# Will this change to a Trainium2 kernel pass its check?

The kernel runs 3 model parts in a row (eva02, sana, gemma270) on the 8 cores of one Trainium2 chip. It is written with Tile and Bass and kept as a source tree under src/, which a build step joins into one file. The check builds it, runs it in the instruction-level simulator with the race detector on, and compares the outputs with a reference. The source before the change passes.

## The change

~~~diff
--- a/src/common/outputs.py
+++ b/src/common/outputs.py
@@ -11,7 +11,6 @@
         for _ in ex.on_first(self.name, self.rows[:, :], announce=first <= 128 < last):
             if first < 128:
                 nc.gpsimd.dma_start(out=self.out[0:128, :], in_=self.tile[:, 0:self.width])
-            if last > 128:
-                a = max(first, 128)
-                nc.gpsimd.dma_start(out=self.out[a:last, :], in_=self.rows[a:last, :])
+            for a in range(max(first, 128), last, 128):
+                nc.gpsimd.dma_start(out=self.out[a:a + 128, :], in_=self.rows[a:a + 128, :])
 
--- a/src/eva02/config.py
+++ b/src/eva02/config.py
@@ -6,6 +6,7 @@
     return 128 if k < HIDDEN_TILES - 1 else 64
 def chunk(j):
     return slice(j * CHUNK, j * CHUNK + CHUNK)
+PARTS = ((slice(0, 512), 2), (slice(512, 896), 3), (slice(896, 1024), 6))
 def half(ch):
     return slice(ch * 512, ch * 512 + 512)
 
--- a/src/eva02/hidden.py
+++ b/src/eva02/hidden.py
@@ -1,7 +1,7 @@
 from src.common.ops import ADD, FN, MULT, SUB
 from src.common.turn import Turner
 from src.common.warm import spin
-from src.eva02.config import EPS, HIDDEN_TILES, half, width
+from src.eva02.config import EPS, HIDDEN_TILES, PARTS, half, width
 from src.gemma270 import cache
 def scalars(env, s, t):
     nc, m = env.nc, (env.norms["e_h"], env.norms["e_p"])
@@ -28,18 +28,21 @@
         w = width(k)
         tiles.append((hid[:, k * 128:k * 128 + w], h[k], v("e_g_hid", k)[0:w], v("e_b_hid", k)[0:w], t["hidT"][0:w, tile, k, :]))
     return Turner(nc, s, env.arena, env.consts.ident, tiles, banks, free, lanes)
-def product(env, s, t, tile, k, ch, w, bank, first):
-    p = width(k)
-    return env.nc.tensor.matmul(env.arena.bank(bank), t["hidT"][0:p, tile, k, :], w[0:p, k % 3, half(ch)], start=first and k == 0, stop=k == 10)
+def product(env, s, t, tile, k, cols, w, bank, first):
+    p, n = width(k), cols.stop - cols.start
+    return env.nc.tensor.matmul(env.arena.bank(bank)[:, 0:n], t["hidT"][0:p, tile, k, :], w[0:p, k % 3, cols], start=first and k == 0, stop=k == 10)
+def open_own(env, part):
+    cols, bank = part
+    return env.rows.open(env.consts.ones, env.arena.bank(bank)[:, 0:cols.stop - cols.start], "e_b_down", cols)
 def down_partner(env, s, t):
     nc, ar = env.nc, env.arena
     keys = cache.turn_keys(env, s, t, 0, [4, 5, 6, 7], lanes=(s.act, s.dve))
     m, ready = scalars(env, s, t)
-    for ch in range(2):
-        v = env.rows.open(env.consts.ones, ar.bank(2 + ch), "e_b_down", half(ch))
+    for part in PARTS[0:2]:
+        v = open_own(env, part)
     s.hold(s.pe, s.pe.sig(v), ar.pairs[1])
     s.reads(env.rows.tile)
-    spin(nc, s, ar, 0, env.consts.ident, t["h2T"][:].rearrange("p a b -> p (a b)")[:, 0:512], 5, [])
+    spin(nc, s, ar, 0, env.consts.ident, t["h2T"][:].rearrange("p a b -> p (a b)")[:, 0:512], 8, [])
     par = turned(env, s, t, 1, m[1], ready[1], [4, 5], keys, (s.act, s.dve))
     par.pair(0)
     par.pair(1)
@@ -53,7 +56,7 @@
                 env.stream.lift("stats", s, s.pe, s.pe.n)
         s.pe.wait(*par.got[k])
         for ch in range(2):
-            v = product(env, s, t, 1, k, ch, loads[-1][1], ch, True)
+            v = product(env, s, t, 1, k, half(ch), loads[-1][1], ch, True)
             if k == 10:
                 last[ch] = s.pe.sig(v)
         if k in (0, 2, 4, 6):
@@ -70,25 +73,26 @@
     s.reads(env.consts.half, env.vec_a.cols)
     return loads
 def down_own(env, s, t, loads, keys):
-    last = {}
-    for ch in range(2):
+    last = []
+    open_own(env, PARTS[2])
+    for cols, bank in PARTS:
         for k in range(HIDDEN_TILES):
-            v = product(env, s, t, 0, k, ch, loads[k // 3][1], 2 + ch, False)
+            v = product(env, s, t, 0, k, cols, loads[k // 3][1], bank, False)
             if k == 10:
-                last[ch] = s.pe.sig(v)
+                last.append(s.pe.sig(v))
             elif k % 4 == 1 and keys.left:
                 keys.group()
                 if k == 9:
                     env.stream.lift("part", s, s.pe, s.pe.n)
     for n, _ in loads:
-        env.stream.give(s, n, last[1])
+        env.stream.give(s, n, last[-1])
     s.uses(t["hidT"])
     return last
 def add_partner(env, s, t):
     return s.dve.sig(env.nc.vector.tensor_tensor(out=t["x2"][:], in0=t["x2"][:], in1=t["part_in"][:], op=ADD))
-def residual(env, s, t, last, ch, ready):
-    c5 = half(ch)
-    s.dve.wait(s.pe, last[ch])
+def residual(env, s, t, last, i, ready):
+    cols, bank = PARTS[i]
+    s.dve.wait(s.pe, last[i])
     s.dve.wait(s.dve, ready)
-    return s.dve.sig(env.nc.vector.tensor_tensor(out=t["y"][:, c5], in0=t["x2"][:, c5], in1=env.arena.bank(2 + ch), op=ADD))
+    return s.dve.sig(env.nc.vector.tensor_tensor(out=t["y"][:, cols], in0=t["x2"][:, cols], in1=env.arena.bank(bank)[:, 0:cols.stop - cols.start], op=ADD))
 
--- a/src/sana/enter.py
+++ b/src/sana/enter.py
@@ -2,6 +2,7 @@
 from src.common.ops import FN
 from src.common.turn import Turner
 from src.common.warm import spin
+from src.eva02.config import PARTS
 from src.eva02.hidden import add_partner, down_own, residual
 from src.gemma270 import cache, hand
 from src.sana.config import EPS, HALF, HEADS
@@ -11,9 +12,10 @@
     a = residual(env, s, t, last, 0, x2)
     norm.chunk(x[:, 0:512], (s.dve, a))
     norm.chunk(x[:, 0:128])
-    b = residual(env, s, t, last, 1, x2)
+    for i in (1, 2):
+        b = residual(env, s, t, last, i, x2)
+        norm.chunk(x[:, PARTS[i][0]], (s.dve, b))
     s.hold(s.dve, b, x)
-    norm.chunk(x[:, 512:1024], (s.dve, b))
     norm.finish()
     for n in range(2):
         env.rows.open(env.consts.ones, ar.bank(n)[:, 0:HALF], "s_b_k", slice(n * HALF, n * HALF + HALF))
@@ -75,7 +77,7 @@
     nc = env.nc
     x2 = add_partner(env, s, t)
     last = down_own(env, s, t, loads, cache.Keys(env, s, t, 1, [4, 5], lanes=(s.act,)))
-    s.pool.wait(s.pe, last[1])
+    s.pool.wait(s.pe, last[-1])
     s.pool.sig(nc.gpsimd.memset(t["vv"][:, :, :, 32:33], 1.0))
     s.pool.sig(nc.gpsimd.memset(t["bd"][:], 0.0))
     hand.prepare(env, s, t)
--- a/src/schedule.py
+++ b/src/schedule.py
@@ -53,14 +53,17 @@
         up = sana_layer.attention_section(env, t, ex)
         y0.send(ex)
         ex.to_partner(("h2_s", t["h2T_s_par"][:], t["h2T_s"][:]))
+        y0.store(ex, 0, 512)
         down = sana_layer.up_section(env, t, ex, up)
         ex.to_partner(("part_s", t["part_s_in"][:], t["part_s"][:]))
+        y0.store(ex, 512, 640)
         sana_layer.down_section(env, t, ex, down)
         y1.send(ex)
         y1.store(ex, 0, 128)
-        y0.store(ex, 0, 1024)
+        y0.store(ex, 640, 1024)
         gemma_layer.attention_section(env, t, ex)
-        y1.store(ex, 128, 1024)
+        y1.store(ex, 128, 512)
         gemma_layer.mlp_section(env, t, ex)
+        y1.store(ex, 512, 1024)
         gemma_layer.final_section(env, t, outs[2])
 
~~~

## Review

The change splits the own down product into three column parts, with the third part on bank 6, and spreads output stores over several points of the schedule. Which engines, tiles and banks do the present functions in src/eva02/hidden.py use, and in what order?

~~~text
$ cat -n src/eva02/hidden.py | sed -n '1,80p'
1	from src.common.ops import ADD, FN, MULT, SUB
2	from src.common.turn import Turner
3	from src.common.warm import spin
4	from src.eva02.config import EPS, HIDDEN_TILES, half, width
5	from src.gemma270 import cache
6	def scalars(env, s, t):
7	    nc, m = env.nc, (env.norms["e_h"], env.norms["e_p"])
8	    s.dve.sig(nc.vector.tensor_copy(t["stat_all"][:, 0], t["stat"][:]))
9	    n = s.dve.sig(nc.vector.tensor_copy(t["stat_all"][:, 1], t["stat_par"][:]))
10	    s.dve.wait(s.dve, n)
11	    flat, ready = t["stat_all"][:].rearrange("p a b c -> p (a b) c"), []
12	    for i in (1, 0):
13	        src = flat[:, 1:3] if i else flat[:, 0:4:3]
14	        n = s.dve.sig(nc.vector.bn_aggr(out=m[i]["mv"][:], in_=src))
15	        s.act.wait(s.dve, n)
16	        ready.append(s.act.sig(nc.scalar.activation(out=m[i]["rs"][:], in_=m[i]["mv"][:, 1:2], func=FN.Abs_reciprocal_sqrt, bias=env.consts.eps[EPS], scale=1.0)))
17	    s.uses(*(x for y in m for x in (y["mv"], y["rs"])), t["stat_all"], t["stat_par"], t["stat"])
18	    s.reads(env.consts.small)
19	    return m, ready[::-1]
20	def turned(env, s, t, tile, m, ready, banks, free, lanes):
21	    nc, v, hid, h = env.nc, env.vec_a, t["hid"][:, tile], []
22	    s.dve.wait(s.act, ready)
23	    for a, b in ((0, 256), (256, 768), (768, 1344)):
24	        n = s.dve.sig(nc.vector.tensor_scalar(out=hid[:, a:b], in0=hid[:, a:b], scalar1=m["mv"][:, 0:1], scalar2=m["rs"][:], op0=SUB, op1=MULT))
25	        h += [(s.dve, n)] * ((b - a + 127) // 128)
26	    tiles = []
27	    for k in range(HIDDEN_TILES):
28	        w = width(k)
29	        tiles.append((hid[:, k * 128:k * 128 + w], h[k], v("e_g_hid", k)[0:w], v("e_b_hid", k)[0:w], t["hidT"][0:w, tile, k, :]))
30	    return Turner(nc, s, env.arena, env.consts.ident, tiles, banks, free, lanes)
31	def product(env, s, t, tile, k, ch, w, bank, first):
32	    p = width(k)
33	    return env.nc.tensor.matmul(env.arena.bank(bank), t["hidT"][0:p, tile, k, :], w[0:p, k % 3, half(ch)], start=first and k == 0, stop=k == 10)
34	def down_partner(env, s, t):
35	    nc, ar = env.nc, env.arena
36	    keys = cache.turn_keys(env, s, t, 0, [4, 5, 6, 7], lanes=(s.act, s.dve))
37	    m, ready = scalars(env, s, t)
38	    for ch in range(2):
39	        v = env.rows.open(env.consts.ones, ar.bank(2 + ch), "e_b_down", half(ch))
40	    s.hold(s.pe, s.pe.sig(v), ar.pairs[1])
41	    s.reads(env.rows.tile)
42	    spin(nc, s, ar, 0, env.consts.ident, t["h2T"][:].rearrange("p a b -> p (a b)")[:, 0:512], 5, [])
43	    par = turned(env, s, t, 1, m[1], ready[1], [4, 5], keys, (s.act, s.dve))
44	    par.pair(0)
45	    par.pair(1)
46	    spin(nc, s, ar, 0, env.consts.ident, t["h2T"][:].rearrange("p a b -> p (a b)")[:, 0:512], 2, [])
47	    own = turned(env, s, t, 0, m[0], ready[0], [6, 7], keys, (s.act, s.dve))
48	    loads, last = [], {}
49	    for k in range(HIDDEN_TILES):
50	        if k % 3 == 0:
51	            loads.append(env.stream.take(s))
52	            if k == 0:
53	                env.stream.lift("stats", s, s.pe, s.pe.n)
54	        s.pe.wait(*par.got[k])
55	        for ch in range(2):
56	            v = product(env, s, t, 1, k, ch, loads[-1][1], ch, True)
57	            if k == 10:
58	                last[ch] = s.pe.sig(v)
59	        if k in (0, 2, 4, 6):
60	            par.pair(k // 2 + 2)
61	        elif k < 10:
62	            own.pair({1: 0, 3: 1, 5: 2, 7: 3, 8: 4, 9: 5}[k])
63	    s.act.wait(s.pe, last[0])
64	    s.hold(s.act, s.act.sig(nc.scalar.copy(t["part_out"][:, 0:512], ar.bank(0))), t["part_out"], ar.pairs[0])
65	    s.dve.wait(s.pe, last[1])
66	    s.hold(s.dve, s.dve.sig(nc.vector.tensor_copy(t["part_out"][:, 512:1024], ar.bank(1))), t["part_out"], ar.pairs[0])
67	    s.hold_all(par.got[-3:], ar.pairs[2])
68	    s.hold_all(own.got[-3:], ar.pairs[3], t["hidT"])
69	    s.hold(s.pe, last[1], t["hid"], t["h2T"])
70	    s.reads(env.consts.half, env.vec_a.cols)
71	    return loads
72	def down_own(env, s, t, loads, keys):
73	    last = {}
74	    for ch in range(2):
75	        for k in range(HIDDEN_TILES):
76	            v = product(env, s, t, 0, k, ch, loads[k // 3][1], 2 + ch, False)
77	            if k == 10:
78	                last[ch] = s.pe.sig(v)
79	            elif k % 4 == 1 and keys.left:
80	                keys.group()
~~~

The lines show own transposes on banks 6 and 7 and key groups in down_own. The hazards so far are the reuse of bank 6 and keys sharing it. What does src/sana/enter.py do around down_own, and which banks are claimed there?

~~~text
$ cat -n src/sana/enter.py | sed -n '1,80p'
1	from src.common.norm import RowNorm
2	from src.common.ops import FN
3	from src.common.turn import Turner
4	from src.common.warm import spin
5	from src.eva02.hidden import add_partner, down_own, residual
6	from src.gemma270 import cache, hand
7	from src.sana.config import EPS, HALF, HEADS
8	def first_norm(env, s, t, last, x2):
9	    nc, ar, x, xh, v = env.nc, env.arena, t["y"], t["xh_s"], env.vec_b
10	    norm = RowNorm(env, s, "s_a", EPS)
11	    a = residual(env, s, t, last, 0, x2)
12	    norm.chunk(x[:, 0:512], (s.dve, a))
13	    norm.chunk(x[:, 0:128])
14	    b = residual(env, s, t, last, 1, x2)
15	    s.hold(s.dve, b, x)
16	    norm.chunk(x[:, 512:1024], (s.dve, b))
17	    norm.finish()
18	    for n in range(2):
19	        env.rows.open(env.consts.ones, ar.bank(n)[:, 0:HALF], "s_b_k", slice(n * HALF, n * HALF + HALF))
20	    spin(nc, s, ar, 7, env.consts.ident, t["hidT"][:, 0, 0:4, :].rearrange("p a b -> p (a b)"), 6, [])
21	    s.act.wait(s.dve, a)
22	    c = s.act.sig(nc.scalar.copy(x[:, 1024:1152], x[:, 0:128]))
23	    s.hold(s.act, c, x)
24	    before = [(s.act, s.act.n), (s.dve, s.dve.n)]
25	    q = [norm.apply(xh[:, i * 256:i * 256 + 256], x[:, i * 256:i * 256 + 256]) for i in range(4)]
26	    tiles = [(xh[:, k % 8 * 128:k % 8 * 128 + 128], q[k % 8 // 2], v("s_g_a", k), v("s_b_a", k), t["hT_s"][:, k, :]) for k in range(9)]
27	    return Turner(nc, s, ar, env.consts.ident, tiles, [6, 7], before, lanes=(s.act, s.dve))
28	def key_value(env, s, t, tile, h, banks, before=()):
29	    nc, ar = env.nc, env.arena
30	    if env.kv is None:
31	        env.kv = [env.stream.take(s) for _ in range(3)]
32	    first, rest, last = (w for _, w in env.kv)
33	    for i, key in enumerate(("s_b_k", "s_b_v")):
34	        out = [ar.bank(b)[:, 0:HALF] for b in banks[i]]
35	        w = lambda k, i=i: rest[:, i, k - 6] if k > 5 else (last if i else first)[:, k]
36	        if tile or i:
37	            for n in range(2):
38	                env.rows.open(env.consts.ones, out[n], key, slice(n * HALF, n * HALF + HALF))
39	        if tile and i:
40	            for n in range(2):
41	                for k in range(9):
42	                    v = nc.tensor.matmul(out[n], h(k), w(k)[:, n * HALF:n * HALF + HALF], start=False, stop=k == 8)
43	                yield i, n, s.pe.sig(v)
44	            continue
45	        for k in range(9):
46	            if k in before and not i:
47	                before[k]()
48	            src = h(k)
49	            for n in range(2):
50	                v = nc.tensor.matmul(out[n], src, w(k)[:, n * HALF:n * HALF + HALF], start=False, stop=k == 8)
51	                if k == 8:
52	                    yield i, n, s.pe.sig(v)
53	def evacuate(env, s, t, tile, banks, i, n, p):
54	    nc, src = env.nc, env.arena.bank(banks[i][n])[:, 0:HALF]
55	    lane = s.dve if i else s.act
56	    lane.wait(s.pe, p)
57	    if i:
58	        out = t["vv"][:, tile, 9 * n:9 * n + 9, 0:32]
59	        return lane, lane.sig(nc.vector.tensor_copy(out, src.rearrange("p (a b) -> p a b", b=32)))
60	    return lane, lane.sig(nc.scalar.activation(out=t["kk"][:, tile, n * HALF:n * HALF + HALF], in_=src, func=FN.Relu))
61	def state(env, s, t, got):
62	    nc, ar = env.nc, env.arena
63	    ps = ar.bank(6)[:, 0:165].rearrange("p (j f) -> p j f", f=33)
64	    for h in range(HEADS):
65	        for w in got[h // 9]:
66	            s.pe.wait(*w)
67	        j, r = h // 4, slice(h % 4 * 32, h % 4 * 32 + 32)
68	        for tile in range(2):
69	            v = nc.tensor.matmul(ps[r, j], t["kk"][:, tile, h * 32:h * 32 + 32], t["vv"][:, tile, h, :], start=tile == 0, stop=tile == 1)
70	    s.dve.wait(s.pe, s.pe.sig(v))
71	    s.dve.sig(nc.vector.tensor_copy(t["state"][64:128, 0:132], ar.bank(6)[64:128, 0:132]))
72	    s.hold(s.dve, s.dve.sig(nc.vector.tensor_copy(t["state"][0:64, :], ar.bank(6)[0:64, 0:165])), t["state"], ar.pairs[3])
73	OWN, PAR = ((0, 1), (2, 3)), ((4, 5), (0, 1))
74	def run(env, s, t, loads):
75	    nc = env.nc
76	    x2 = add_partner(env, s, t)
77	    last = down_own(env, s, t, loads, cache.Keys(env, s, t, 1, [4, 5], lanes=(s.act,)))
78	    s.pool.wait(s.pe, last[1])
79	    s.pool.sig(nc.gpsimd.memset(t["vv"][:, :, :, 32:33], 1.0))
80	    s.pool.sig(nc.gpsimd.memset(t["bd"][:], 0.0))
~~~

The lines show that down_own relies on rows opened earlier, whereas the change opens one more part inside down_own. In which order does src/schedule.py run the sections, and where do the old stores and sends of y0 and y1 stand?

~~~text
$ cat -n src/schedule.py | sed -n '1,75p'
1	from src.common import exchange
2	from src.common.outputs import Gathered
3	from src.eva02 import layer as eva02_layer
4	from src.eva02 import loads as eva02_loads
5	from src.eva02 import plan as eva02_plan
6	from src.gemma270 import cache
7	from src.gemma270 import layer as gemma_layer
8	from src.gemma270 import loads as gemma_loads
9	from src.gemma270 import plan as gemma_plan
10	from src.sana import layer as sana_layer
11	from src.sana import loads as sana_loads
12	from src.sana import plan as sana_plan
13	def add_loads(env):
14	    e, s, g = (lambda n: env.ins["eva02_" + n]), (lambda n: env.ins["sana_" + n]), (lambda n: env.ins["gemma270_" + n])
15	    eva, sana, st = eva02_loads.loads(e), sana_loads.loads(s), env.stream
16	    st.add(eva[:1])
17	    st.fence("start")
18	    st.add(eva[1:10])
19	    st.add(gemma_loads.keys(g, 0))
20	    st.fence("mix")
21	    st.add(eva[10:12])
22	    st.fence("h_mlp")
23	    st.add(eva[12:])
24	    st.add(gemma_loads.keys(g, 1))
25	    st.add(sana[:3])
26	    st.fence("stats")
27	    st.fence("part")
28	    st.add(sana[3:6])
29	    st.fence("h_s")
30	    st.add(sana[6:9])
31	    st.fence("states")
32	    st.add(sana[9:11])
33	    st.add(gemma_loads.keys(g, 2))
34	    st.add(sana[11:14])
35	    st.add(gemma_loads.keys(g, 3))
36	    st.add(sana[14:15])
37	    st.fence("h2_s")
38	    st.add(sana[15:])
39	    st.add(gemma_loads.weights(g)[:3])
40	    st.fence("part_s")
41	    st.add(gemma_loads.weights(g)[3:5])
42	    st.fence("tokens")
43	    st.add(gemma_loads.weights(g)[5:])
44	def run(env, outs):
45	    add_loads(env)
46	    t = env.arena.place_all(eva02_plan.PLAN | sana_plan.PLAN | gemma_plan.plan())
47	    env.stream.then("h_mlp", lambda s: cache.load_values(env, s, t, 0))
48	    env.stream.then("stats", lambda s: cache.load_values(env, s, t, 1))
49	    y0, y1 = (Gathered(env, f"y{i}", t[n], w, outs[i]) for i, (n, w) in enumerate((("y", 1024), ("y1", 1152))))
50	    with exchange.opened(env.tc, t, [y0.rows, y1.rows]) as cc:
51	        ex = exchange.Exchange(env.tc, cc)
52	        sana_layer.enter_section(env, t, ex, eva02_layer.run(env, t, ex))
53	        up = sana_layer.attention_section(env, t, ex)
54	        y0.send(ex)
55	        ex.to_partner(("h2_s", t["h2T_s_par"][:], t["h2T_s"][:]))
56	        down = sana_layer.up_section(env, t, ex, up)
57	        ex.to_partner(("part_s", t["part_s_in"][:], t["part_s"][:]))
58	        sana_layer.down_section(env, t, ex, down)
59	        y1.send(ex)
60	        y1.store(ex, 0, 128)
61	        y0.store(ex, 0, 1024)
62	        gemma_layer.attention_section(env, t, ex)
63	        y1.store(ex, 128, 1024)
64	        gemma_layer.mlp_section(env, t, ex)
65	        gemma_layer.final_section(env, t, outs[2])
~~~

The diff shows stores issued on gpsimd inside ex.on_first, with announce true for the ranges that span row 128. What does src/common/exchange.py, which schedule.py imports, do with the announce argument, and which semaphore counts and waits guard the gathered rows and the later partner exchanges?

~~~text
$ cat -n src/common/exchange.py | sed -n '1,80p'
1	from concourse import mybir
2	from concourse.replica_groups import get_cc_xor_peer_info
3	from src.common.ops import GROUPS
4	NAMES = ("h0", "h1", "h2", "h3", "mix", "h_mlp", "stats", "part", "h_s", "states", "h2_s", "part_s", "tokens", "x2", "parts", "y0", "y1", "sent")
5	PAIR_INC = 16
6	class Exchange:
7	    def __init__(self, tc, cc):
8	        self.tc, self.cc, self.sem = tc, cc, dict(zip(NAMES, cc.sems))
9	    def gather(self, name, out, in_, pattern="R p f -> S p R f", block=False):
10	        self._broadcast(name, out, in_, block, repeat=pattern)
11	    def swap(self, name, out, in_, pattern="R P S F -> S P R F", block=False):
12	        self._broadcast(name, out, in_, block, rearrange=pattern)
13	    def _broadcast(self, name, out, in_, block, **how):
14	        inc = self.cc.remote_dma_broadcast_einops(out, in_, remote_sem=self.sem[name], local_sem=self.sem["sent"], **how)
15	        self.cc.wait_inc(self.sem["sent"], self.tc.nc.gpsimd.remote_dma_broadcast_local_sem_inc, acquire_for_writing=[in_], block_collective=True)
16	        self.cc.wait_inc(self.sem[name], inc, acquire=[out], block_collective=block)
17	    def _arms(self):
18	        for arm in self.tc.SwitchCoreId([mybir.EngineType.Pool]):
19	            core = arm.logical % 128
20	            yield core % 8, lambda x, arm=arm, core=core: get_cc_xor_peer_info(core, x, node_id_4=arm.node_id_4)
21	    def _send(self, name, out, in_, peer, **how):
22	        self.cc.remote_dma(out, in_, remote_sem=self.sem[name], pid=peer.peer_pid, routing_id=peer.peer_routing_id, dma_engine_mask=peer.peer_dma_mask, **how)
23	    def to_partner(self, *transfers):
24	        for _, route in self._arms():
25	            peer = route(1)
26	            for name, out, in_ in transfers:
27	                self._send(name, out, in_, peer, local_sem=self.sem["sent"])
28	            total = len(transfers) * bin(peer.peer_dma_mask).count("1")
29	            self.cc.wait_inc(self.sem["sent"], total, acquire_for_writing=[x[2] for x in transfers], block_collective=True)
30	        for name, out, _ in transfers:
31	            self.cc.wait_inc(self.sem[name], PAIR_INC, acquire=[out])
32	    def to_first(self, name, slot, in_):
33	        for rank, route in self._arms():
34	            if rank:
35	                self._send(name, slot(rank), in_, route(rank))
36	    def on_first(self, name, out, announce=True):
37	        for rank, route in self._arms():
38	            if rank == 0:
39	                core = route.__defaults__[1]
40	                total = sum(bin(get_cc_xor_peer_info(core + r, r).peer_dma_mask).count("1") for r in range(1, 8))
41	                if announce:
42	                    self.cc.wait_inc(self.sem[name], total, acquire=[out])
43	                yield core
44	def buffers(t):
45	    return [t[n][:] for n in ("b0", "b1", "b2", "b3", "own", "h2T_par", "stat_par", "part_in", "hT_s_par", "every", "h2T_s_par", "part_s_in", "x_in", "x2_all", "parts")]
46	def opened(tc, t, rows):
47	    return tc.collective(replica_groups=GROUPS, shared_outs=buffers(t) + [r[:, :] for r in rows], sems=len(NAMES))
~~~

hidden.py and enter.py import cache from src/gemma270, and down_own calls keys.group between products. Which banks, lanes, waits and turn order do Keys and turn_keys use?

~~~text
$ cat -n src/gemma270/cache.py | sed -n '1,75p'
1	from src.gemma270.loads import KEY_TILES
2	VALUE_PARTS = 6
3	def load_values(env, s, t, b):
4	    src = env.ins["gemma270_v_past"][b, 0].rearrange("(p t) e -> p t e", p=128)
5	    for a in range(0, 17, 6):
6	        tiles = slice(a, min(a + 6, 17))
7	        env.nc.sync.dma_start(out=t["V"][:, b, tiles], in_=src[:, tiles]).then_inc(env.sem("values"), 16)
8	    s.hold(s.pe, max(s.pe.n, 1), t["V"])
9	class Keys:
10	    def __init__(self, env, s, t, i, banks, free=(), lanes=None):
11	        self.env, self.s, self.t, self.banks, self.free, self.lanes = env, s, t, banks, free, lanes or (s.act,)
12	        self.b, self.t0, t1 = KEY_TILES[i]
13	        self.load, self.w = env.stream.take(s)
14	        self.left = [(j, a, min(a + 4, t1)) for j in range(2) for a in range(self.t0, t1, 4)]
15	        self.read, self.n = {}, 0
16	        s.uses(t["KT"])
17	    def group(self):
18	        nc, ar, s = self.env.nc, self.env.arena, self.s
19	        (j, a, z), bank, lane = self.left.pop(0), self.banks[self.n % len(self.banks)], self.lanes[self.n % len(self.lanes)]
20	        for x in self.read.get(bank, self.free):
21	            s.pe.wait(*x)
22	        for k in range(a, z):
23	            v = nc.tensor.transpose(ar.bank16(bank)[:, (k - a) * 128:(k - a) * 128 + 128], self.w[:, k - self.t0, j * 128:j * 128 + 128], self.env.consts.ident)
24	        p = s.pe.sig(v)
25	        lane.wait(s.pe, p)
26	        dst, src = self.t["KT"][:, self.b, j, a * 128:z * 128], ar.bank16(bank)[:, 0:(z - a) * 128]
27	        self.read[bank] = [(lane, lane.sig(nc.scalar.copy(dst, src) if lane is s.act else nc.vector.tensor_copy(dst, src)))]
28	        self.n += 1
29	        if not self.left:
30	            self.env.stream.give(s, self.load, p)
31	    def readers(self):
32	        return [x for r in self.read.values() for x in r]
33	def turn_keys(env, s, t, i, banks, free=(), lanes=None):
34	    keys = Keys(env, s, t, i, banks, free, lanes)
35	    while keys.left:
36	        keys.group()
37	    return keys.readers()
~~~

The lines show bank 6 lies in pairs[3] and the Keys of down_own groups on banks 4 and 5. Which files and lines define KEY_TILES and the section, hold, uses and reads functions?

~~~text
$ grep -rnE 'def (section|hold|hold_all|uses|reads|sig|wait|wait_dma|lift|give|take|chunk|finish|apply|settle)\(|class |RowBias\(|\.rows = |rows\.load|rows\.wait|KEY_TILES' src
src/sana/layer.py:37:class KeysBetween:
src/sana/layer.py:41:    def take(self, i, free):
src/sana/attend.py:33:    env.rows.wait(s)
src/common/rowbias.py:2:class RowBias:
src/common/rowbias.py:12:    def wait(self, s):
src/common/turn.py:2:class Turner:
src/common/norm.py:5:class RowNorm:
src/common/norm.py:11:    def chunk(self, src, *ready):
src/common/norm.py:19:    def finish(self):
src/common/norm.py:25:    def apply(self, out, src):
src/common/outputs.py:2:class Gathered:
src/common/outputs.py:5:        self.rows = env.nc.dram_tensor(name + "_rows", [1024, width], BF16)
src/common/arena.py:9:class Arena:
src/common/stream.py:2:class Load:
src/common/stream.py:5:class Stream:
src/common/stream.py:19:    def lift(self, name, s, lane, count):
src/common/stream.py:58:    def take(self, s):
src/common/stream.py:64:    def give(self, s, n, count):
src/common/stream.py:68:    def settle(self):
src/common/lanes.py:2:class Lane:
src/common/lanes.py:5:    def sig(self, inst):
src/common/lanes.py:9:    def wait(self, other, n):
src/common/lanes.py:13:    def wait_dma(self, sem, n):
src/common/lanes.py:15:class Section:
src/common/lanes.py:21:    def hold(self, lane, n, *tensors):
src/common/lanes.py:23:    def hold_all(self, waits, *tensors):
src/common/lanes.py:26:    def uses(self, *tensors):
src/common/lanes.py:28:    def reads(self, *tensors):
src/common/lanes.py:40:class Lanes:
src/common/lanes.py:46:    def section(self, name):
src/common/consts.py:10:class Consts:
src/common/vectors.py:2:class Vectors:
src/common/vectors.py:9:        self.rows = arena.place(name + "_rows", [128, 128], BF16, "consts", at + 512)
src/common/env.py:8:class Env:
src/common/env.py:17:        self.rows = RowBias(tc, arena, "rows", "rows", 0, 2176, [
src/common/exchange.py:6:class Exchange:
src/gemma270/cache.py:1:from src.gemma270.loads import KEY_TILES
src/gemma270/cache.py:9:class Keys:
src/gemma270/cache.py:12:        self.b, self.t0, t1 = KEY_TILES[i]
src/gemma270/loads.py:2:KEY_TILES = ((0, 0, 9), (0, 9, 17), (1, 0, 9), (1, 9, 17))
(52 lines in all)
~~~

KEY_TILES at line 2 gives eight tiles for index 1, hence four groups in down_own, and the fence part is lifted in the first column part. Bank 6's first write now comes at the head of down_own, so how does src/common/lanes.py order a new section against tensors held by an earlier section?

~~~text
$ cat -n src/common/lanes.py | sed -n '1,80p'
1	from contextlib import contextmanager
2	class Lane:
3	    def __init__(self, eng, sem):
4	        self.eng, self.sem, self.n, self.seen = eng, sem, 0, {}
5	    def sig(self, inst):
6	        inst.then_inc(self.sem, 1)
7	        self.n += 1
8	        return self.n
9	    def wait(self, other, n):
10	        if n > self.seen.get(id(other), 0):
11	            self.seen[id(other)] = n
12	            self.eng.wait_ge(other.sem, n)
13	    def wait_dma(self, sem, n):
14	        self.eng.wait_ge(sem, n)
15	class Section:
16	    def __init__(self, nc, sems):
17	        self.pe, self.act, self.dve, self.pool = (
18	            Lane(e, s) for e, s in zip((nc.tensor, nc.scalar, nc.vector, nc.gpsimd), sems)
19	        )
20	        self.done, self.all, self.read, self.late, self.norm_read = {}, [], [], [], {}
21	    def hold(self, lane, n, *tensors):
22	        self.done.setdefault((lane.sem, n), []).extend(t[:] for t in tensors)
23	    def hold_all(self, waits, *tensors):
24	        for w in waits:
25	            self.hold(*w, *tensors)
26	    def uses(self, *tensors):
27	        self.all.extend(tensors)
28	    def reads(self, *tensors):
29	        self.read.extend(tensors)
30	    def close(self):
31	        first = max(self.pe.n - 1, 1)
32	        for tensor, given in self.late:
33	            if not given():
34	                self.hold(self.pe, first, tensor)
35	        self.hold(self.dve, 1, *self.read)
36	        lanes = [x for x in (self.pe, self.act, self.dve, self.pool) if x.n]
37	        for x in lanes:
38	            self.hold(x, x.n, *self.all)
39	        return self.done
40	class Lanes:
41	    def __init__(self, tc):
42	        self.tc = tc
43	        self.sets = [[tc.alloc_semaphore(f"{e}{i}") for e in ("pe", "act", "dve", "pool")] for i in range(2)]
44	        self.turn = 0
45	    @contextmanager
46	    def section(self, name):
47	        s = Section(self.tc.nc, self.sets[self.turn])
48	        self.turn ^= 1
49	        done = {}
50	        with self.tc.tile_critical(name=name, done=done):
51	            yield s
52	            done.update(s.close())
~~~

lanes.py shows that sections hand a done map to tile_critical, which must order bank 6 at the boundary. Where in lib/concourse are tile_critical and wait_inc with block_collective defined?

~~~text
$ grep -rnE 'def (tile_critical|wait_inc|collective|SwitchCoreId|remote_dma|_?end_critical|_?enter_critical)|block_collective' lib/concourse
(library or docs, not printed)
~~~

The grep points to lib/concourse/tile.py line 727 for wait_inc and 607 for its token. What order does an announced wait give to later reads of the gathered rows?

~~~text
$ cat -n lib/concourse/tile.py | sed -n '727,806p'
(library or docs, not printed)
~~~

The same grep points to lib/concourse/tile.py line 607, which describes the collective object and its tokens. What does the text say of arms of a core switch?

~~~text
$ cat -n lib/concourse/tile.py | sed -n '596,675p'
(library or docs, not printed)
~~~

Arms may announce different totals with wait_inc; the join after them pads to the largest, so a store of gathered rows in a later switch waits for the largest y0 total announced. Which pages describe a critical section's entry waits?

~~~text
$ grep -rnE 'tile_critical.*(entry|wait|start|done)|critical section.*(wait|entry|entr|begin|start)|done=' docs
(library or docs, not printed)
~~~

The grep points to docs/trainium-docs/programming-models/02-tile.md lines 118 to 160. Do these lines order section entry against done?

~~~text
$ cat -n docs/trainium-docs/programming-models/02-tile.md | sed -n '116,175p'
(library or docs, not printed)
~~~

The page's line 153 says that, with done=, Tile orders an instruction of the body behind what came earlier on the tensors which that instruction accesses, so the opening matmul on bank 6 follows the copies held by the section before. Does the changed kernel pass the check?

## Verdict

1. The change splits the own down product into columns 0-511, 512-895 and 896-1023 on banks 2, 3 and 6, and spreads the output stores.
2. Bank 6: own turner copies are held on pairs[3] (hidden.py 68). Tile makes the opening matmul wait for them. Keys uses banks 4 and 5, the spin bank 7. The next turner waits for dve.n, taken after the third residual (enter.py 24).
3. Counts: KEY_TILES[1] gives 8 tiles, so four groups; the third lifts "part" once and the fourth falls in the second part. Ring slots and the bd and vv memsets wait for last[-1].
4. Stores: announcements fall once, on (0,512) and (128,512); later stores follow, and joins keep the largest count. Ranges cover rows 0-1023. y is read earlier than before.
5. The risk that weighs most is rank 0 waiting for y0 before sending part_s. Peers send y0 before h2_s and part_s (schedule.py 54-57), so likely no cycle closes.

Forecast: passes.

## The check

~~~text
tile_stack_eva02_sana_gemma270.py: 48 modules, 2067 lines
Relative error of output 0 in the simulator: 4.927e-03
Relative error of output 1 in the simulator: 4.369e-03
Relative error of output 2 in the simulator: 5.789e-03
1 passed
~~~

## What the pass rests on

The run passed with errors of 4.927e-03, 4.369e-03 and 5.789e-03 on outputs 0 to 2. The third residual reads bank 6 after a wait for last[2], the new part's own count. Does a library line in lib/concourse name a check on reading an unfinished PSUM accumulation, apart from the race detector?

~~~text
$ grep -rnE 'accumulation group|pending.?zero|unfinished accum|accumulat.*(not stopped|without stop|still open|in progress)|class (RaceCondition|SemaphoreRace)' lib/concourse
(library or docs, not printed)
~~~

No printed line so far shows whether another DVE wait on the tensor engine lies between the residuals and the first reuse of bank 6. Which lines of src/common/warm.py, the spin helper used in first_norm, wait or signal?

~~~text
$ grep -rnE 'wait|sig|matmul|def ' src/common/warm.py
1:def spin(nc, s, arena, bank, lhsT, rhs, n, ready):
3:        s.pe.wait(*w)
6:        v = nc.tensor.matmul(arena.bank(bank)[:, 0:width], lhsT, rhs, start=True, stop=True)
7:    return s.pe.sig(v)
~~~

The changed file is now in src/. Which lines does down_own use for the counts of the three parts, and which line of residual waits for the part that it adds?

~~~text
$ cat -n src/eva02/hidden.py | sed -n '70,100p'
70	    s.hold_all(par.got[-3:], ar.pairs[2])
71	    s.hold_all(own.got[-3:], ar.pairs[3], t["hidT"])
72	    s.hold(s.pe, last[1], t["hid"], t["h2T"])
73	    s.reads(env.consts.half, env.vec_a.cols)
74	    return loads
75	def down_own(env, s, t, loads, keys):
76	    last = []
77	    open_own(env, PARTS[2])
78	    for cols, bank in PARTS:
79	        for k in range(HIDDEN_TILES):
80	            v = product(env, s, t, 0, k, cols, loads[k // 3][1], bank, False)
81	            if k == 10:
82	                last.append(s.pe.sig(v))
83	            elif k % 4 == 1 and keys.left:
84	                keys.group()
85	                if k == 9:
86	                    env.stream.lift("part", s, s.pe, s.pe.n)
87	    for n, _ in loads:
88	        env.stream.give(s, n, last[-1])
89	    s.uses(t["hidT"])
90	    return last
91	def add_partner(env, s, t):
92	    return s.dve.sig(env.nc.vector.tensor_tensor(out=t["x2"][:], in0=t["x2"][:], in1=t["part_in"][:], op=ADD))
93	def residual(env, s, t, last, i, ready):
94	    cols, bank = PARTS[i]
95	    s.dve.wait(s.pe, last[i])
96	    s.dve.wait(s.dve, ready)
97	    return s.dve.sig(env.nc.vector.tensor_tensor(out=t["y"][:, cols], in0=t["x2"][:, cols], in1=env.arena.bank(bank)[:, 0:cols.stop - cols.start], op=ADD))
~~~

The printed lines of warm.py give spin a Tensor-engine wait and signal and no DVE wait; line 95 of hidden.py is the DVE wait for each part, and the grep showed no rule on open accumulations. Does the run still pass if the third part's residual waits for the second part's count?

The wait at line 95 of src/eva02/hidden.py holds DVE until the eleven products of a part have finished in its bank. In the patch the third residual waits for last[1], which comes before the products of columns 896 to 1023. DVE then reads 128 columns of bank 6 while the Tensor engine may still accumulate into them. Between two instructions of one section's body Tile puts in no wait (02-tile.md, line 118), so the race detector should report a RaceCondition between a Tensor-engine matmul and the DVE tensor_tensor.

~~~diff
--- a/src/eva02/hidden.py
+++ b/src/eva02/hidden.py
@@ -92,7 +92,7 @@
     return s.dve.sig(env.nc.vector.tensor_tensor(out=t["x2"][:], in0=t["x2"][:], in1=t["part_in"][:], op=ADD))
 def residual(env, s, t, last, i, ready):
     cols, bank = PARTS[i]
-    s.dve.wait(s.pe, last[i])
+    s.dve.wait(s.pe, last[min(i, 1)])
     s.dve.wait(s.dve, ready)
     return s.dve.sig(env.nc.vector.tensor_tensor(out=t["y"][:, cols], in0=t["x2"][:, cols], in1=env.arena.bank(bank)[:, 0:cols.stop - cols.start], op=ADD))
 
~~~

The build should go through and the simulator should stop, likely with a PsumBankConflict on pair3, bank 6, between the third part's matmul on the Tensor engine and the DVE tensor_tensor at line 97 of hidden.py.

~~~text
tile_stack_eva02_sana_gemma270.py: 48 modules, 2067 lines
E   concourse.bass_interp.WorkerRaceCondition: Worker process crashed during simulation: 5 (exit code 1), 6 (exit code 1)
E   Worker 5 raised bass_rust.PsumBankConflict: PSUM bank conflict (core 4): DVE READ(pair3) and the earlier PE WRITE(pair3) both use PSUM bank 6, partitions 0-31, and nothing orders them: the earlier instruction is PE instruction #759 and engine DVE is only synchronized with PE instructions through #749. Two engines may not access one 2048-byte PSUM bank within the same 32-partition quadrant at the same time, reads included and whether or not their bytes overlap (here partitions 0-127 on PE and 0-127 on DVE): the bank is one single-ported RAM per partition and the hardware does not arbitrate. On trn2 the NEFF runs to completion and NRT reports TRAINIUM_NC_ERROR_TYPE_PSUM_COLLISION (NRT_EXEC_COMPLETED_WITH_ERR, code 1004), a colliding read can return corrupted data and a colliding Activation or DVE write is mostly dropped; measured for every pairing of a PE write, an Activation read or write and a DVE read or write in one block, clean across quadrants and across banks. Order the two with a semaphore wait, or put them on different banks. (neuron-cc's scheduler fences such pairs, in a 
E   Prior Instruction I-7381 :  PE Matmult out=[dt.float32@pair3_set:[[1024, 128], [1, 128]]] in=[dt.bfloat16@timed_kernel/slot0_94_set+896:[[3584, 128], [1, 128]], dt.bfloat16@timed_kernel/hidT_161_set+1152:[[2816, 128], [1, 128]]] start_tensor_calc=False stop_tensor_calc=False tile_size=(128, 128) tile_position=(0, 0)  layer=timed_kernel
E   Current Instruction I-7407 : DVE TensorTensor wait:S[act0]>=38 out=[dt.bfloat16@timed_kernel/y_162_set+896:[[1152, 128], [1, 128]]] in=[dt.float32@timed_kernel/x2_154_set+896:[[1024, 128], [1, 128]], dt.float32@pair3_set:[[1024, 128], [1, 128]]] op=AluOpType.add  update:S[dve1]++1 layer=timed_kernel
E   Prior WRITE AP: PhysicalAccessPattern(ap=[[1024, 128], [1, 128]], offset=0, dtype=dt.float32, dynamic_ap_info=None, memref='pair3', memsetref='pair3_set', shape_register=None, bass_ap=None)
E   Current READ AP: PhysicalAccessPattern(ap=[[1024, 128], [1, 128]], offset=0, dtype=dt.float32, dynamic_ap_info=None, memref='pair3', memsetref='pair3_set', shape_register=None, bass_ap=None)
E   Prior Instruction Traceback:
E     File "test_sim_stack_eva02_sana_gemma270.py", line 1161, in test_tile_stack_eva02_sana_gemma270
E       _rtest()
E     File "test_sim_stack_eva02_sana_gemma270.py", line 867, in test_tile_stack_eva02_sana_gemma270
E       _ret = tile_stack_eva02_sana_gemma270_kernel(tc, ins, outs)
E     File "src/main.py:17, in tile_stack_eva02_sana_gemma270_kernel
E       schedule__run(common_env__Env(tc, common_arena__Arena(tc.nc, ctx), ins), outs)
E     File "src/schedule.py:52, in schedule__run
E       sana_layer__enter_section(env, t, ex, eva02_layer__run(env, t, ex))
E     File "src/sana/layer.py:25, in sana_layer__enter_section
E       sana_enter__run(env, s, t, loads)
E     File "src/sana/enter.py:79, in sana_enter__run
E       last = eva02_hidden__down_own(env, s, t, loads, gemma270_cache__Keys(env, s, t, 1, [4, 5], lanes=(s.act,)))
E     File "src/eva02/hidden.py:80, in eva02_hidden__down_own
E       v = eva02_hidden__product(env, s, t, 0, k, cols, loads[k // 3][1], bank, False)
E     File "src/eva02/hidden.py:33, in eva02_hidden__product
E       return env.nc.tensor.matmul(env.arena.bank(bank)[:, 0:n], t["hidT"][0:p, tile, k, :], w[0:p, k % 3, cols], start=first and k == 0, stop=k == 10)
E   Current Instruction Traceback:
E     File "test_sim_stack_eva02_sana_gemma270.py", line 1161, in test_tile_stack_eva02_sana_gemma270
E       _rtest()
E     File "test_sim_stack_eva02_sana_gemma270.py", line 867, in test_tile_stack_eva02_sana_gemma270
E       _ret = tile_stack_eva02_sana_gemma270_kernel(tc, ins, outs)
E     File "src/main.py:17, in tile_stack_eva02_sana_gemma270_kernel
E       schedule__run(common_env__Env(tc, common_arena__Arena(tc.nc, ctx), ins), outs)
E     File "src/schedule.py:52, in schedule__run
E       sana_layer__enter_section(env, t, ex, eva02_layer__run(env, t, ex))
E     File "src/sana/layer.py:25, in sana_layer__enter_section
E       sana_enter__run(env, s, t, loads)
E     File "src/sana/enter.py:84, in sana_enter__run
E       turner = sana_enter__first_norm(env, s, t, last, x2)
E     File "src/sana/enter.py:16, in sana_enter__first_norm
E       b = eva02_hidden__residual(env, s, t, last, i, x2)
E     File "src/eva02/hidden.py:97, in eva02_hidden__residual
E       return s.dve.sig(env.nc.vector.tensor_tensor(out=t["y"][:, cols], in0=t["x2"][:, cols], in1=env.arena.bank(bank)[:, 0:cols.stop - cols.start], op=common_ops__ADD))
E   (The other workers' errors are in this exception's `raised`, and on stderr.)
1 failed
~~~

## Why

In src/eva02/hidden.py, down_own signals the PE semaphore at the k == 10 product of each part, and residual makes DVE wait for last[i] before it adds that part's bank to x2. For columns 896 to 1023 the bank is 6. That version passed. With last[min(i, 1)] in the wait, worker 5 raised PsumBankConflict at the third add: DVE was synchronized with PE only through #749, and the earlier matmul was #759. Both stand in the body of one section, where by 02-tile.md (line 118) Tile adds no waits between instructions. The runs do not isolate the bias opening, the norm chunks or the split stores.

In these runs each add held when DVE waited for the last product into the bank it read; the third failed on an earlier part's count.

Read before the verdict: src/eva02/hidden.py:1-80, src/sana/enter.py:1-80, src/schedule.py:1-75, src/common/exchange.py:1-80, src/gemma270/cache.py:1-75, src/common/lanes.py:1-80, lib/concourse/tile.py:727-806, lib/concourse/tile.py:596-675, docs/trainium-docs/programming-models/02-tile.md:116-175.
